# Will this change to a Trainium2 kernel pass its check?

The kernel runs 3 model parts in a row (vitl, musicgen, llama1b) on the 8 cores of one Trainium2 chip. It is written with Tile and Bass and kept as a source tree under src/, which a build step joins into one file. The check builds it, runs it in the instruction-level simulator with the race detector on, and compares the outputs with a reference. The source before the change passes.

## The change

~~~diff
--- a/src/common/exchange.py
+++ b/src/common/exchange.py
@@ -26,6 +26,6 @@
         self._arrives(slot + w.h, inc, out)
     def normed(self, w):
         self.gather_half(4, w, w.yn, w.norm)
-    def result(self, w, out, slot):
-        self.gather_half(slot, w, w.top, out)
+    def result(self, w, rows, out, slot):
+        self.gather_half(slot, w, rows, out)
 
--- a/src/common/mlp.py
+++ b/src/common/mlp.py
@@ -1,13 +1,10 @@
 from src.common.mix import send_tile
 from src.common.ops import group, tile
 def up_half(k, s, w, weight, act):
-    for pair in (0, 1):
-        bank = k.banks.of(w.h, pair, 1)
-        for i in (0, 1):
-            m = 2 * pair + i
-            group(k, s, bank[:, 192 * i : 192 * i + 192], [(weight[:, j, 128 * m : 128 * m + 128], w.hT[:, j, :]) for j in range(8)])
-        for i in (0, 1):
-            act(s, w, 2 * pair + i, bank[:, 192 * i : 192 * i + 192])
+    for m in range(4):
+        bank = k.banks.of(w.h, m // 2, m % 2)[:, 0:192]
+        group(k, s, bank, [(weight[:, j, 128 * m : 128 * m + 128], w.hT[:, j, :]) for j in range(8)])
+        act(s, w, m, bank)
 def down_half(k, s, w, weight):
     for t in (0, 1):
         send_tile(k, s, w, t, [(w.hidT[:, m, tile(t)], weight[:, m, :]) for m in range(4)])
--- a/src/common/owner.py
+++ b/src/common/owner.py
@@ -18,24 +18,22 @@
             if t == 1:
                 s.pe(ins)
     return banks
-def top_part(k, s, w, banks, done):
+def top_part(k, s, top, banks, done):
     nc = k.nc
     for i in (1, 0):
         nc.scalar.wait_ge(*done(i))
-        a = s.act(nc.scalar.activation(out=w.top[:, LR[i]], in_=banks[i], func=F.Copy))
-    s.ends(s.act, w.top)
+        a = s.act(nc.scalar.activation(out=top[:, LR[i]], in_=banks[i], func=F.Copy))
+    s.ends(s.act, top)
     return a
-def own_norm(k, s, w, banks, eps, low, meanwhile):
+def own_norm(k, s, w, out, banks, eps, low):
     nc, m = k.nc, w.moments
     nc.vector.wait_ge(s.pe.sem, s.pe.n)
     stat = s.dve(nc.vector.bn_stats(out=m.raw[0:OWN, 0, :], in_=banks[0]))
     pe, act, dve = s.pe, s.act, s.dve
-    top = top_part(k, s, w, banks, lambda i: (pe.sem, pe.n) if i else (dve.sem, stat))
+    top = top_part(k, s, out, banks, lambda i: (pe.sem, pe.n) if i else (dve.sem, stat))
     nc.vector.wait_ge(act.sem, top - 1)
     s.dve(nc.vector.bn_stats(out=m.raw[0:OWN, 1, :], in_=banks[1]))
     r, b = scales(k, s, m, OWN, eps)
-    if meanwhile is not None:
-        meanwhile(s)
     if w.h:
         nc.scalar.wait_ge(s.pool.sem, b)
         s.act(nc.scalar.activation(out=w.yn[:, LEFT], in_=banks[0], func=F.Identity, bias=m.rs[0:OWN, 1:2], scale=m.rs[0:OWN, 0:1]))
@@ -49,24 +47,23 @@
     s.ends(s.act, w.yn)
     if low:
         nc.vector.wait_ge(act.sem, a)
-        s.dve(nc.vector.tensor_tensor(out=w.low[:, LEFT], in0=banks[0], in1=w.top[:, LEFT], op=A.subtract))
-        s.dve(nc.vector.tensor_tensor(out=w.low[:, RIGHT], in0=banks[1], in1=w.top[:, RIGHT], op=A.subtract))
-def own(k, name, w, residual, eps=None, low=False, meanwhile=None):
+        s.dve(nc.vector.tensor_tensor(out=w.low[:, LEFT], in0=banks[0], in1=out[:, LEFT], op=A.subtract))
+        s.dve(nc.vector.tensor_tensor(out=w.low[:, RIGHT], in0=banks[1], in1=out[:, RIGHT], op=A.subtract))
+def own(k, name, w, residual, eps=None, low=False, out=None):
+    out = w.top if out is None else out
     with k.section(name) as s:
         banks = sum_rows(k, s, w, residual)
         if eps is None:
             pe, n = s.pe, s.pe.n
-            top_part(k, s, w, banks, lambda i: (pe.sem, n))
-            if meanwhile is not None:
-                meanwhile(s)
+            top_part(k, s, out, banks, lambda i: (pe.sem, n))
         else:
-            own_norm(k, s, w, banks, eps, low, meanwhile)
+            own_norm(k, s, w, out, banks, eps, low)
             s.until(s.dve, *w.moments.all())
             s.until(s.pool, *w.moments.all(), k.consts.power)
             s.until(s.act, w.moments.rs)
         for count in (s.act, s.dve):
             s.until(count, k.banks.of(w.h, 0, 0), k.banks.of(w.h, 0, 1))
         s.until(s.pe, *w.recv, k.consts.sel)
-        s.until(s.dve, *([w.low, w.top] if low else []))
-        s.until(s.pe, *k.tensors_of(*(x for pair in residual for x in pair), but=[w.top, w.low] if low else [w.top]))
+        s.until(s.dve, *([w.low, out] if low else []))
+        s.until(s.pe, *k.tensors_of(*(x for pair in residual for x in pair), but=[out, w.low] if low else [out]))
 
--- a/src/musicgen/attn.py
+++ b/src/musicgen/attn.py
@@ -2,11 +2,10 @@
 from src.common.mix import mix_half
 from src.common.project import q_and_k, values
 from src.common.softmax import softmax_half
-def heads(k, p, h, flip=True):
+def heads(k, p, h):
     w = k.half[h]
     with k.section(f"mg_heads{h}") as s:
-        if flip:
-            flip_half(k, s, w)
+        flip_half(k, s, w)
         flipped(k, s, w)
         hT = lambda j: w.hT[:, j, :]
         q_and_k(k, s, w, hT, p.wq, p.wk, p.bias[:, 0:1], p.bias[:, 1:2])
--- a/src/musicgen/cross.py
+++ b/src/musicgen/cross.py
@@ -3,17 +3,19 @@
 from src.common.project import q_and_k
 from src.common.softmax import softmax_half
 from src.musicgen.config import SOURCE
-def rows(k, p, h, flip=True):
-    w, nc = k.half[h], k.nc
-    with k.section(f"mg_cross_rows{h}") as s:
-        if flip:
-            flip_half(k, s, w)
+def query(k, p, h):
+    w = k.half[h]
+    with k.section(f"mg_query{h}") as s:
+        flip_half(k, s, w)
         flipped(k, s, w)
         q_and_k(k, s, w, lambda j: w.hT[:, j, :], p.cq, None, p.cbias[:], None)
-        nc.tensor.wait_ge(s.dve.sem, s.dve.n)
+        s.until(s.pe, p.cq)
+        s.until(s.dve, w.qT, p.cbias, k.banks.of(h, 0, 1))
+def rows(k, p, h):
+    w = k.half[h]
+    with k.section(f"mg_cross_rows{h}") as s:
         softmax_half(k, s, w, lambda t: [(p.kT, SOURCE)])
-        s.until(s.pe, p.cq, p.kT)
-        s.until(s.dve, p.cbias)
+        s.until(s.pe, p.kT)
 def mix(k, p, h):
     w = k.half[h]
     with k.section(f"mg_cross_mix{h}") as s:
--- a/src/musicgen/mlp.py
+++ b/src/musicgen/mlp.py
@@ -1,11 +1,10 @@
 from src.common.flip import flip_half, flipped
 from src.common.mlp import down_half, up_half
 from src.common.ops import F
-def up(k, p, h, flip=True):
+def up(k, p, h):
     w, nc = k.half[h], k.nc
     with k.section(f"mg_up{h}") as s:
-        if flip:
-            flip_half(k, s, w)
+        flip_half(k, s, w)
         flipped(k, s, w)
         def act(s, w, m, bank):
             nc.scalar.wait_ge(s.pe.sem, s.pe.n)
@@ -13,7 +12,7 @@
         up_half(k, s, w, p.up, act)
         s.ends(s.act, w.hidT)
         s.until(s.pe, p.up)
-        s.until(s.act, p.ubias, k.banks.of(h, 0, 1), k.banks.of(h, 1, 1))
+        s.until(s.act, p.ubias, *k.banks.half(h))
 def down(k, p, h):
     w = k.half[h]
     with k.section(f"mg_down{h}") as s:
--- a/src/musicgen/own.py
+++ b/src/musicgen/own.py
@@ -1,11 +1,11 @@
 from src.common.owner import own
 from src.musicgen.config import EPS
-def after_attention(k, p, h, meanwhile=None):
+def after_attention(k, p, h, before):
     w = k.half[h]
-    own(k, f"mg_own{h}", w, [(k.consts.ident[0:24, 0:24], w.top)], EPS, low=True, meanwhile=meanwhile)
-def after_cross(k, p, h, meanwhile=None):
+    own(k, f"mg_own{h}", w, [(k.consts.ident[0:24, 0:24], before)], EPS, low=True)
+def after_cross(k, p, h):
     w, eye = k.half[h], k.consts.ident[0:24, 0:24]
-    own(k, f"mg_own_cross{h}", w, [(eye, w.top), (eye, w.low)], EPS, low=True, meanwhile=meanwhile)
+    own(k, f"mg_own_cross{h}", w, [(eye, w.top), (eye, w.low)], EPS, low=True)
 def result(k, p, h):
     w, eye = k.half[h], k.consts.ident[0:24, 0:24]
     own(k, f"mg_out{h}", w, [(eye, w.top), (eye, w.low)])
--- a/src/musicgen/prepare.py
+++ b/src/musicgen/prepare.py
@@ -21,9 +21,6 @@
     return [([p.wq, p.wk, p.wv], p.vec, "b_a", p.bias, None), ([p.cq], p.vec, "b_c", p.cbias, None)]
 def later_products(p):
     return [([p.up], p.vec, "b_m", p.ubias, None)]
-def heads(k, p):
-    fold.scale(k, "mg_scale_a", [p.wq, p.wk, p.wv], p.vec, "g_a")
-def later(k, p):
-    fold.scale(k, "mg_scale_c", [p.cq], p.vec, "g_c")
-    fold.scale(k, "mg_scale_m", [p.up], p.vec, "g_m")
+def scale(k, p, name, gain):
+    fold.scale(k, f"mg_scale_{name}", [getattr(p, name)], p.vec, gain)
 
--- a/src/schedule.py
+++ b/src/schedule.py
@@ -41,9 +41,8 @@
     first, second = k.half
     x, llama = k.x, l.loads()
     enter(k, v, m, l, llama)
-    for h in (0, 1):
-        vitl_attn.rows(k, v, h)
     for w in k.half:
+        vitl_attn.rows(k, v, w.h)
         vitl_attn.mix(k, v, w.h)
         x.scatter_half(w)
     fold.products(k, "vitl_fold", [vitl_mlp.products(v)], 3)
@@ -55,40 +54,50 @@
         vitl_own.after_attention(k, v, w.h)
         x.normed(w)
     consts.preload(k, F.Sigmoid)
-    fold.products(k, "mg_fold", mg_prepare.products(m), 3)
-    fold.biases(k, "mg_fold_out", mg_prepare.products(m), 3)
-    mg_prepare.source(k, m)
+    fold.products(k, "mg_fold", mg_prepare.products(m), 7)
     k.stream.pump(m.loads()[9:], "mg_load_mlp", behind=[second.norm])
-    for w in k.half:
-        vitl_mlp.up(k, v, w.h)
-        vitl_mlp.down(k, v, w.h)
-        x.scatter_half(w)
-    mg_prepare.heads(k, m)
+    vitl_mlp.up(k, v, 0)
+    vitl_mlp.down(k, v, 0)
+    x.scatter_half(first)
+    fold.biases(k, "mg_fold_out", mg_prepare.products(m), 7)
+    mg_prepare.scale(k, m, "wq", "g_a")
+    vitl_mlp.up(k, v, 1)
+    mg_prepare.scale(k, m, "wk", "g_a")
+    vitl_mlp.down(k, v, 1)
+    x.scatter_half(second)
+    mg_prepare.scale(k, m, "wv", "g_a")
     for w in k.half:
         vitl_own.result(k, v, w.h)
         x.normed(w)
     consts.preload(k, F.Exp)
+    mg_prepare.source(k, m)
+    for w in k.half:
+        x.result(w, v.y[w.h], w.rows, 6)
     k.stream.pump(llama[0:2], "llama_load0", behind=[second.norm])
-    for h in (0, 1):
-        mg_attn.heads(k, m, h)
-        mg_attn.rows(k, m, h)
-    for w in k.half:
-        mg_attn.mix(k, m, w.h)
-        x.scatter_half(w)
-    for w in k.half:
-        x.result(w, w.rows, 6)
+    mg_attn.heads(k, m, 0)
+    mg_attn.rows(k, m, 0)
+    mg_attn.heads(k, m, 1)
+    mg_attn.mix(k, m, 0)
+    x.scatter_half(first)
+    mg_attn.rows(k, m, 1)
     fold.products(k, "mg_fold_m", mg_prepare.later_products(m), 3)
     fold.biases(k, "mg_fold_m_out", mg_prepare.later_products(m), 3)
-    mg_prepare.later(k, m)
+    mg_prepare.scale(k, m, "cq", "g_c")
+    mg_attn.mix(k, m, 1)
+    x.scatter_half(second)
     for w in k.half:
-        mg_own.after_attention(k, m, w.h)
+        mg_own.after_attention(k, m, w.h, v.y[w.h])
         x.normed(w)
     k.stream.pump(llama[2:4], "llama_load2", behind=[second.norm])
-    for h in (0, 1):
-        mg_cross.rows(k, m, h)
-    for w in k.half:
-        mg_cross.mix(k, m, w.h)
-        x.scatter_half(w)
+    mg_cross.query(k, m, 0)
+    mg_cross.rows(k, m, 0)
+    mg_cross.query(k, m, 1)
+    mg_cross.mix(k, m, 0)
+    x.scatter_half(first)
+    mg_cross.rows(k, m, 1)
+    mg_prepare.scale(k, m, "up", "g_m")
+    mg_cross.mix(k, m, 1)
+    x.scatter_half(second)
     store(k, outs[0], 0, first.rows)
     store(k, outs[0], 1, second.rows)
     for w in k.half:
@@ -102,18 +111,18 @@
     mg_mlp.up(k, m, 1)
     l.vec.widen()
     mg_own.result(k, m, 0)
-    x.result(first, first.rows1, 4)
+    x.result(first, first.top, first.rows1, 4)
     mg_mlp.down(k, m, 1)
     x.scatter_half(second)
     consts.preload(k, F.Silu)
+    llama_rows.pick(k, l)
     k.stream.pump(llama[6:12], "llama_load6", behind=[first.rows1])
     llama_rows.flip(k, l)
-    llama_rows.pick(k, l)
     store(k, outs[1], 0, first.rows1)
     llama_rows.scale(k, l)
     llama_gate.gate(k, l)
     mg_own.result(k, m, 1)
-    x.result(second, second.rows1, 4)
+    x.result(second, second.top, second.rows1, 4)
     store(k, outs[1], 1, second.rows1)
     for q in (0, 1):
         llama_down.down(k, l, q)
--- a/src/vitl/mlp.py
+++ b/src/vitl/mlp.py
@@ -10,11 +10,10 @@
         s.dve(k.nc.vector.tensor_scalar(out=p.bgate[:], in0=p.bup[:], scalar1=GATE, scalar2=None, op0=A.mult))
         s.until(s.dve, p.bup, p.bgate)
     fold.scale(k, "vitl_scale", [p.up], p.vec, "g_m")
-def up(k, p, h, flip=True):
+def up(k, p, h):
     w, nc, freed = k.half[h], k.nc, {}
     with k.section(f"vitl_up{h}") as s:
-        if flip:
-            flip_half(k, s, w)
+        flip_half(k, s, w)
         flipped(k, s, w)
         def act(s, w, m, bank):
             gate = p.gate[m % 2]
@@ -22,16 +21,13 @@
             if m >= 2:
                 nc.scalar.wait_ge(s.dve.sem, freed[m - 2])
             n = s.act(nc.scalar.activation(out=gate[:], in_=bank, func=F.Sigmoid, bias=p.bgate[:, m : m + 1], scale=GATE))
-            if m % 2:
-                nc.vector.wait_ge(s.act.sem, n)
-                for i in (m - 1, m):
-                    src = k.banks.of(w.h, m // 2, 1)[:, 192 * (i % 2) : 192 * (i % 2) + 192]
-                    freed[i] = s.dve(nc.vector.scalar_tensor_tensor(out=w.hidT[:, i, :], in0=src, scalar=p.bup[:, i : i + 1], in1=p.gate[i % 2][:], op0=A.add, op1=A.mult))
+            nc.vector.wait_ge(s.act.sem, n)
+            freed[m] = s.dve(nc.vector.scalar_tensor_tensor(out=w.hidT[:, m, :], in0=bank, scalar=p.bup[:, m : m + 1], in1=gate[:], op0=A.add, op1=A.mult))
         up_half(k, s, w, p.up, act)
         s.ends(s.dve, w.hidT)
         s.until(s.pe, p.up)
         s.until(s.act, p.bgate)
-        s.until(s.dve, p.bup, *p.gate, k.banks.of(h, 0, 1), k.banks.of(h, 1, 1))
+        s.until(s.dve, p.bup, *p.gate, *k.banks.half(h))
 def down(k, p, h):
     w = k.half[h]
     with k.section(f"vitl_down{h}") as s:
--- a/src/vitl/own.py
+++ b/src/vitl/own.py
@@ -4,7 +4,7 @@
 def after_attention(k, p, h):
     eye, ones = k.consts.ident[0:24, 0:24], k.consts.ones[:]
     own(k, f"vitl_own{h}", k.half[h], [(eye, p.xown[h]), (ones, p.bo)], EPS, low=True)
-def result(k, p, h, meanwhile=None):
+def result(k, p, h):
     w, eye = k.half[h], k.consts.ident[0:24, 0:24]
-    own(k, f"vitl_out{h}", w, [(eye, w.top), (eye, w.low), (k.consts.ones[:], p.bdown)], NEXT_EPS, meanwhile=meanwhile)
+    own(k, f"vitl_out{h}", w, [(eye, w.top), (eye, w.low), (k.consts.ones[:], p.bdown)], NEXT_EPS, out=p.y[h])
 
--- a/src/vitl/plan.py
+++ b/src/vitl/plan.py
@@ -14,6 +14,7 @@
         self.n = [entry(f"xn{c}", [128, 1024]) for c in range(3)]
         self.hT = entry("xT", [128, 8, 384])
         self.xown = [entry(f"xown{h}", [OWN, 1024]) for h in (0, 1)]
+        self.y = [a.place("vitl_entry", f"vitl_y{h}", [OWN, 1024], BF16, at=2048 * h) for h in (0, 1)]
         self.bo, self.bdown = entry("vitl_bo", [1, 1024]), entry("vitl_bdown", [1, 1024])
         self.gate = [a.place("flipT", f"vitl_gate{t}", [128, 192], F32, at=1536 * t) for t in (0, 1)]
         self.moments = [Moments(k, "vitl_entry", f"mx{c}") for c in range(3)]
~~~

## Review

The diff reorders src/schedule.py heavily, puts vitl_y into the vitl_entry region and changes the banks that up_half uses. To begin from the largest hunk: in what order does the old schedule issue sections, and what stands around the moved calls?

~~~text
$ cat -n src/schedule.py | sed -n '1,80p'
1	import concourse.bass as bass
2	from concourse import mybir
3	from src.common import consts, fold
4	from src.common.core import Core
5	from src.common.exchange import Exchange
6	from src.common.ops import BF16, F
7	from src.common.stream import Stream
8	from src.common.work import Half
9	from src.llama1b import down as llama_down
10	from src.llama1b import gate as llama_gate
11	from src.llama1b import rows as llama_rows
12	from src.llama1b.plan import Plan as LlamaPlan
13	from src.musicgen import attn as mg_attn
14	from src.musicgen import cross as mg_cross
15	from src.musicgen import mlp as mg_mlp
16	from src.musicgen import own as mg_own
17	from src.musicgen import prepare as mg_prepare
18	from src.musicgen.plan import Plan as MgPlan
19	from src.vitl import attn as vitl_attn
20	from src.vitl import enter as vitl_enter
21	from src.vitl import mlp as vitl_mlp
22	from src.vitl import own as vitl_own
23	from src.vitl.plan import Plan as VitlPlan
24	E = mybir.EngineType
25	def store(k, out, h, rows):
26	    for t in (0, 1):
27	        at = 96 * (2 * h + t)
28	        k.nc.sync.dma_start(out=out[at : at + 96, :], in_=rows[:, t, :])
29	def run(tc, ins, outs):
30	    k = Core(tc, ins, outs)
31	    k.ds = bass.ds
32	    k.stream = Stream(k)
33	    k.half = [Half(k, h) for h in (0, 1)]
34	    k.flipT = [k.arena.place("flipT", f"flipT{t}", [128, 768], BF16) for t in (0, 1)]
35	    v, m, l = VitlPlan(k), MgPlan(k), LlamaPlan(k)
36	    k.x = Exchange(k, [t for w in k.half for t in (*w.recv, w.norm, w.rows, w.rows1)])
37	    with tc.manual_schedule(engines={E.Activation, E.DVE, E.Pool, E.SP}):
38	        stages(k, v, m, l, outs)
39	    k.x.close()
40	def stages(k, v, m, l, outs):
41	    first, second = k.half
42	    x, llama = k.x, l.loads()
43	    enter(k, v, m, l, llama)
44	    for h in (0, 1):
45	        vitl_attn.rows(k, v, h)
46	    for w in k.half:
47	        vitl_attn.mix(k, v, w.h)
48	        x.scatter_half(w)
49	    fold.products(k, "vitl_fold", [vitl_mlp.products(v)], 3)
50	    v.vec.widen()
51	    m.vec.widen()
52	    fold.biases(k, "vitl_fold_out", [vitl_mlp.products(v)], 3)
53	    vitl_mlp.prepare(k, v)
54	    for w in k.half:
55	        vitl_own.after_attention(k, v, w.h)
56	        x.normed(w)
57	    consts.preload(k, F.Sigmoid)
58	    fold.products(k, "mg_fold", mg_prepare.products(m), 3)
59	    fold.biases(k, "mg_fold_out", mg_prepare.products(m), 3)
60	    mg_prepare.source(k, m)
61	    k.stream.pump(m.loads()[9:], "mg_load_mlp", behind=[second.norm])
62	    for w in k.half:
63	        vitl_mlp.up(k, v, w.h)
64	        vitl_mlp.down(k, v, w.h)
65	        x.scatter_half(w)
66	    mg_prepare.heads(k, m)
67	    for w in k.half:
68	        vitl_own.result(k, v, w.h)
69	        x.normed(w)
70	    consts.preload(k, F.Exp)
71	    k.stream.pump(llama[0:2], "llama_load0", behind=[second.norm])
72	    for h in (0, 1):
73	        mg_attn.heads(k, m, h)
74	        mg_attn.rows(k, m, h)
75	    for w in k.half:
76	        mg_attn.mix(k, m, w.h)
77	        x.scatter_half(w)
78	    for w in k.half:
79	        x.result(w, w.rows, 6)
80	    fold.products(k, "mg_fold_m", mg_prepare.later_products(m), 3)
~~~

Those lines gave the old order: the mg_fold products and biases (lines 58-59) ran before vitl_mlp.up, with a last argument of 3; the diff passes 7 and puts vitl up and down between products and biases. What does that argument select, and which bank or tile carries the products until the biases section?

~~~text
$ grep -rnE '.*' src/common/fold.py
1:from src.common.ops import A, group
2:def products(k, name, parts, bank):
3:    bank = k.banks[bank]
4:    with k.section(name) as s:
5:        col = 0
6:        for weights, vec, bias, out, more in parts:
7:            for w in weights:
8:                for m in range(w.shape[2] // 128):
9:                    group(k, s, bank[:, col : col + 1], [(w[:, j, 128 * m : 128 * m + 128], vec.bf16(bias)[:, j : j + 1]) for j in range(8)])
10:                    col += 1
11:            s.until(s.pe, *weights, vec.raw)
12:        s.until(s.pe, bank)
13:def biases(k, name, parts, bank):
14:    nc, bank, col = k.nc, k.banks[bank], 0
15:    with k.section(name) as s:
16:        for weights, vec, bias, out, more in parts:
17:            src = bank[:, col : col + out.shape[1]]
18:            col += out.shape[1]
19:            if more is None:
20:                s.dve(nc.vector.tensor_copy(out=out[:], in_=src))
21:            else:
22:                s.dve(nc.vector.tensor_tensor(out=out[:], in0=src, in1=more, op=A.add))
23:                s.until(s.dve, *k.tensors_of(more))
24:            s.ends(s.dve, out)
25:        s.until(s.dve, bank)
26:def scale(k, name, weights, vec, gain):
27:    with k.section(name) as s:
28:        for w in weights:
29:            for j in range(8):
30:                s.dve(k.nc.vector.tensor_scalar(out=w[:, j, :], in0=w[:, j, :], scalar1=vec[gain][:, j : j + 1], scalar2=None, op0=A.mult))
31:            s.ends(s.dve, w)
32:        s.until(s.dve, vec.wide)
~~~

Line 3 of src/common/fold.py shows that the argument is an index into k.banks, and biases reads the same index at line 14. With 7 now live across vitl_mlp.up and vitl_mlp.down, who else uses k.banks.of?

~~~text
$ grep -rnE 'banks\b|class Banks|def of|def half|4 \* h|return self\.' src
src/vitl/mlp.py:28:                    src = k.banks.of(w.h, m // 2, 1)[:, 192 * (i % 2) : 192 * (i % 2) + 192]
src/vitl/mlp.py:34:        s.until(s.dve, p.bup, *p.gate, k.banks.of(h, 0, 1), k.banks.of(h, 1, 1))
src/vitl/enter.py:1:from src.common.banks import b16
src/vitl/enter.py:39:            warm(k, s, k.banks[2 * c], WARM[c])
src/vitl/enter.py:40:            lo, hi = (b16(k.banks[2 * c + i]) for i in (0, 1))
src/vitl/enter.py:53:        s.until(s.dve, p.hT, p.first.wide, *k.banks.t[0:6:2])
src/vitl/enter.py:54:        s.until(s.act, p.hT, p.first.wide, *k.banks.t[1:6:2])
src/vitl/enter.py:60:            warm(k, s, k.banks.of(h, 0, 1), HEADS_WARM)
src/vitl/enter.py:64:        s.until(s.dve, w.qT, w.kT, p.cols.wide, k.banks.of(h, 0, 1))
src/vitl/enter.py:65:        s.until(s.act, w.v, k.banks.of(h, 1, 1))
src/musicgen/mlp.py:16:        s.until(s.act, p.ubias, k.banks.of(h, 0, 1), k.banks.of(h, 1, 1))
src/musicgen/attn.py:15:        s.until(s.dve, w.qT, w.kT, p.bias, k.banks.of(h, 0, 1))
src/musicgen/attn.py:16:        s.until(s.act, w.v, k.banks.of(h, 1, 1))
src/musicgen/prepare.py:1:from src.common.banks import b16
src/musicgen/prepare.py:5:    nc, bank = k.nc, k.banks[3]
src/common/flip.py:1:from src.common.banks import b16
src/common/flip.py:6:    warm(k, s, k.banks.of(w.h, 0, 0), FLIP[w.h])
src/common/flip.py:8:        bank = b16(k.banks.of(w.h, t, 0))
src/common/flip.py:20:    s.ends(s.dve, w.hT, k.banks.of(w.h, 0, 0))
src/common/flip.py:21:    s.ends(s.act, w.hT, k.banks.of(w.h, 1, 0))
src/common/mix.py:1:from src.common.banks import b16
src/common/mix.py:9:    warm(k, s, k.banks.of(w.h, 0, 1), MIX[w.h])
src/common/mix.py:12:        bank, vs = k.banks.of(w.h, t, 1), values(t)
src/common/mix.py:14:            r = slice(64 * head, 64 * head + 64)
src/common/mix.py:28:    bank, n = b16(k.banks.of(w.h, t, 0)), vs[0][1]
src/common/mix.py:41:    left, right = k.banks.of(w.h, t, 0), k.banks.of(w.h, t, 1)
src/common/norm.py:8:        return self.raw, self.mv, self.rs
src/common/owner.py:8:    banks = [k.banks.of(w.h, 0, i)[0:OWN, :] for i in (0, 1)]
src/common/owner.py:9:    for bank, cols in zip(banks, LR):
src/common/owner.py:13:        warm(k, s, k.banks.of(w.h, 1, 0), OWN_WARM[w.h])
src/common/owner.py:14:        s.until(s.pe, k.banks.of(w.h, 1, 0))
src/common/owner.py:16:        for bank, cols in zip(banks, LR):
src/common/owner.py:20:    return banks
src/common/owner.py:21:def top_part(k, s, w, banks, done):
src/common/owner.py:25:        a = s.act(nc.scalar.activation(out=w.top[:, LR[i]], in_=banks[i], func=F.Copy))
src/common/owner.py:28:def own_norm(k, s, w, banks, eps, low, meanwhile):
src/common/owner.py:31:    stat = s.dve(nc.vector.bn_stats(out=m.raw[0:OWN, 0, :], in_=banks[0]))
src/common/owner.py:33:    top = top_part(k, s, w, banks, lambda i: (pe.sem, pe.n) if i else (dve.sem, stat))
src/common/owner.py:35:    s.dve(nc.vector.bn_stats(out=m.raw[0:OWN, 1, :], in_=banks[1]))
src/common/owner.py:41:        s.act(nc.scalar.activation(out=w.yn[:, LEFT], in_=banks[0], func=F.Identity, bias=m.rs[0:OWN, 1:2], scale=m.rs[0:OWN, 0:1]))
(93 lines in all)
~~~

The k.banks object is built with the core: what arithmetic turns (h, t, n) into an index in the file of that name?

~~~text
$ cat -n src/common/banks.py | sed -n '1,30p'
1	from src.common.ops import BF16, F32
2	class Banks:
3	    def __init__(self, nc):
4	        self.t = [nc.alloc_psum_tensor(f"bank{i}", [128, 512], F32) for i in range(8)]
5	    def of(self, half, tile, i):
6	        return self.t[4 * half + 2 * tile + i]
7	    def half(self, half):
8	        return self.t[4 * half : 4 * half + 4]
9	    def __getitem__(self, i):
10	        return self.t[i]
11	def b16(bank):
12	    return bank[:].bitcast(BF16)
~~~

Lines 5-8 of src/common/banks.py give 4*1 + 2*1 + 1 = 7, so bank 7 is of(1,1,1), while half 0 holds banks 0 to 3. Next, the diff places vitl_y0 and vitl_y1 at 0 and 2048 of vitl_entry: which tiles of the vitl plan lie in that region?

~~~text
$ cat -n src/vitl/plan.py | sed -n '1,30p'
1	from src.common.norm import Moments
2	from src.common.ops import BF16, F32, OWN
3	from src.common.vectors import Columns, Vectors, over_channels
4	class Plan:
5	    def __init__(self, k):
6	        a, ins = k.arena, k.ins
7	        i = self.ins = {n.removeprefix("vitl_"): ins[n] for n in ins if n.startswith("vitl_")}
8	        self.wq, self.wk, self.wv = (a.place(f"vitl_{n}", f"vitl_{n}", [128, 8, 128], BF16) for n in ("wq", "wk", "wv"))
9	        self.wo = a.place("vitl_wo", "vitl_wo", [128, 1024], BF16)
10	        self.up = a.place("vitl_up", "vitl_up", [128, 8, 512], BF16)
11	        self.down = a.place("vitl_down", "vitl_down", [128, 4, 1024], BF16)
12	        entry = lambda name, shape, dtype=BF16: a.place("vitl_entry", name, shape, dtype)
13	        self.x = [entry(f"x{c}", [128, 1024]) for c in range(3)]
14	        self.n = [entry(f"xn{c}", [128, 1024]) for c in range(3)]
15	        self.hT = entry("xT", [128, 8, 384])
16	        self.xown = [entry(f"xown{h}", [OWN, 1024]) for h in (0, 1)]
17	        self.bo, self.bdown = entry("vitl_bo", [1, 1024]), entry("vitl_bdown", [1, 1024])
18	        self.gate = [a.place("flipT", f"vitl_gate{t}", [128, 192], F32, at=1536 * t) for t in (0, 1)]
19	        self.moments = [Moments(k, "vitl_entry", f"mx{c}") for c in range(3)]
20	        c = over_channels
21	        self.first = Vectors(k, "vitl", [("g_a", c(i["g_a"][:])), ("b_a", c(i["b_a"][:]))])
22	        self.vec = Vectors(k, "vitl_m", [("g_m", c(i["g_m"][:])), ("b_m", c(i["b_m"][:]))])
23	        self.cols = Columns(k, "vitl", [(n, i[b][:].unsqueeze(0)) for n, b in (("bq", "b_q"), ("bk", "b_k"), ("bv", "b_v"), ("bup", "b_up"))])
24	        self.bup = a.place("const", "vitl_up_bias", [128, 4], F32)
25	        self.bgate = a.place("const", "vitl_gate_bias", [128, 4], F32)
26	    def loads(self):
27	        i = self.ins
28	        t = lambda n: i[n][:, :].rearrange("(p j) e -> p j e", j=8)
29	        return [(self.wk, t("w_k")), (self.wq, t("w_q")), (self.wv, t("w_v")), (self.wo, i["w_o"][:, :]), (self.up, t("w_up")),
30	                (self.bo, i["b_o"][:].unsqueeze(0)), (self.down, i["w_down"][:, :].rearrange("(m p) e -> p m e", p=128)),
~~~

From the same hunk of src/vitl/plan.py, vitl_y lives in the region vitl_entry; by src/schedule.py it must now survive until mg_own reads it. Who else places tiles in vitl_entry?

~~~text
$ grep -rnE 'vitl_entry|class Arena|def place|def region|def section|def until|def ends|at=|Region|bottom|arena\b' src
src/vitl/plan.py:6:        a, ins = k.arena, k.ins
src/vitl/plan.py:12:        entry = lambda name, shape, dtype=BF16: a.place("vitl_entry", name, shape, dtype)
src/vitl/plan.py:18:        self.gate = [a.place("flipT", f"vitl_gate{t}", [128, 192], F32, at=1536 * t) for t in (0, 1)]
src/vitl/plan.py:19:        self.moments = [Moments(k, "vitl_entry", f"mx{c}") for c in range(3)]
src/musicgen/plan.py:5:        a, ins = k.arena, k.ins
src/musicgen/plan.py:12:        self.mem = a.place("vitl_entry", "mem", [128, 768], BF16)
src/musicgen/plan.py:13:        self.memT = a.place("vitl_entry", "memT", [128, 6, 128], BF16)
src/schedule.py:34:    k.flipT = [k.arena.place("flipT", f"flipT{t}", [128, 768], BF16) for t in (0, 1)]
src/common/norm.py:4:        self.raw = k.arena.place(region, f"{name}_raw", [128, 2, 6], F32)
src/common/norm.py:5:        self.mv = k.arena.place(region, f"{name}_mv", [128, 2], F32)
src/common/norm.py:6:        self.rs = k.arena.place(region, f"{name}_rs", [128, 2], F32)
src/common/arena.py:33:PLAN["vitl_entry"] = PLAN["llama_down"]
src/common/arena.py:38:class Arena:
src/common/arena.py:41:    def place(self, region, name, shape, dtype, at=None):
src/common/work.py:5:        place, self.h = k.arena.place, h
src/common/work.py:6:        tiles = lambda region, name: [place(region, f"{name}{2 * h + t}", [TILE, 1024], BF16, at=(2 * h + t) * 2048) for t in (0, 1)]
src/common/work.py:16:        self.probs = [place("probs", f"probs{2 * h + t}", [TILE, 2, 384], BF16, at=(2 * h + t) * 1536) for t in (0, 1)]
src/common/work.py:17:        self.hidT = place("probs", f"hidT{h}", [128, 4, HALF], BF16, at=3072 * h)
src/common/work.py:19:        self.yn = place("send", f"yn{h}", [OWN, 1024], BF16, at=4096 * h)
src/common/core.py:2:from src.common.arena import Arena
src/common/core.py:23:    def ends(self, count, *tensors):
src/common/core.py:25:    def until(self, count, *tensors):
src/common/core.py:37:        self.arena, self.banks = Arena(tc.nc), Banks(tc.nc)
src/common/core.py:40:    def section(self, name):
src/common/consts.py:5:        place = lambda name, shape, dtype=BF16: k.arena.place("const", name, shape, dtype)
src/common/vectors.py:6:        self.raw = k.arena.place("const", f"{layer}_raw", [128, width], BF16)
src/common/vectors.py:7:        self.wide = k.arena.place("const", f"{layer}_wide", [128, width], F32)
src/common/vectors.py:29:        self.row = k.arena.place("vitl_entry", f"{layer}_row", [1, width], BF16)
src/common/vectors.py:30:        self.wide = k.arena.place("const", f"{layer}_columns", [128, width // 128], F32)
src/common/exchange.py:18:            out, rows, remote_sem=self.cc.sems[slot], repeat="R i f -> S (R i) f")
src/common/exchange.py:25:            out[:], rows[:], remote_sem=self.cc.sems[slot + w.h], repeat="R (t i) f -> S (R i) t f", sizes={"t": 2})
src/build.py:3:The modules import each other as usual, by full path: "from src.common.arena import place", "from src.common import arena".
src/build.py:181:    def place(name):
src/llama1b/plan.py:6:        a, ins = k.arena, k.ins
src/llama1b/plan.py:8:        pieces = lambda n, shape: [a.place(f"llama_{n}", f"llama_{n}{i}", shape, BF16, at=8192 * i) for i in range(4)]
src/llama1b/plan.py:16:        self.y = [a.place("probs", f"l_y{q}", [12, 1024], BF16, at=0) if q == 0 else hid("y1", [12, 1024]) for q in (0, 1)]
~~~

src/common/arena.py:33 makes vitl_entry the same region as llama_down, and src/musicgen/plan.py:12-13 places mem and memT there. How does place lay out tiles with and without at, and do x0 and x1 (src/vitl/plan.py:13) lie where vitl_y now lies?

~~~text
$ cat -n src/common/arena.py | sed -n '1,60p'
1	from src.common.ops import BF16, F32
2	SIZE = {BF16: 2, F32: 4}
3	BASE, END = 16512, 229344
4	KB = 1024
5	WEIGHTS = {
6	    "vitl_wq": 2 * KB, "vitl_wk": 2 * KB, "vitl_wv": 2 * KB, "vitl_wo": 2 * KB,
7	    "vitl_up": 8 * KB, "vitl_down": 8 * KB,
8	    "mg_wq": 2 * KB, "mg_wk": 2 * KB, "mg_wv": 2 * KB, "mg_wo": 2 * KB,
9	    "mg_cq": 2 * KB, "mg_ck": 1536, "mg_cv": 1536, "mg_co": 2 * KB,
10	    "mg_up": 8 * KB, "mg_down": 8 * KB,
11	    "llama_gate": 32 * KB, "llama_up": 32 * KB, "llama_down": 32 * KB,
12	}
13	WORK = {
14	    "norm": 4 * 2 * KB,
15	    "hT": 2 * 3 * KB,
16	    "send": 4 * 2 * KB,
17	    "recv": 4 * 2 * KB,
18	    "probs": 4 * 1536,
19	    "flipT": 2 * 1536,
20	    "heads": 3840,
21	    "own": 4 * 2 * KB,
22	    "const": 4 * KB,
23	}
24	def _ends(start, sizes):
25	    out = {}
26	    for name, size in sizes.items():
27	        out[name] = (start, start + size)
28	        start += size
29	    return out, start
30	PLAN, _w = _ends(0, WEIGHTS)
31	_work, _top = _ends(_w, WORK)
32	PLAN |= _work
33	PLAN["vitl_entry"] = PLAN["llama_down"]
34	PLAN["vitl_rows"] = (PLAN["llama_down"][0] + 6 * KB, PLAN["llama_down"][0] + 14 * KB)
35	PLAN["mg_rows"] = (PLAN["mg_wq"][0], PLAN["mg_wo"][1])
36	PLAN["llama_hid"] = (PLAN["vitl_up"][0], PLAN["vitl_down"][1])
37	assert BASE + _top <= END, BASE + _top - END
38	class Arena:
39	    def __init__(self, nc):
40	        self.nc, self.used = nc, {}
41	    def place(self, region, name, shape, dtype, at=None):
42	        lo, hi = PLAN[region]
43	        size = SIZE[dtype]
44	        for n in shape[1:]:
45	            size *= n
46	        if at is None:
47	            at = self.used.get(region, 0)
48	            self.used[region] = at + (size + 31) // 32 * 32
49	        assert lo + at + size <= hi, (region, name, at, size, hi - lo)
50	        return self.nc.alloc_sbuf_tensor_at(name, list(shape), dtype, offset=BASE + lo + at)
~~~

src/common/core.py:23-40 holds ends, until and section, which the reordered sections and shared banks rely on. What do they declare?

~~~text
$ cat -n src/common/core.py | sed -n '1,80p'
1	from concourse import mybir
2	from src.common.arena import Arena
3	from src.common.banks import Banks
4	ENGINES = ("pe", "act", "dve", "pool", "sp")
5	SETS = 8
6	class Count:
7	    def __init__(self, sem):
8	        self.sem, self.n = sem, 0
9	    def __call__(self, ins, by=1):
10	        ins.then_inc(self.sem, by)
11	        self.n += by
12	        return self.n
13	class Section:
14	    def __init__(self, core, name):
15	        self.core, self.name, self.done, self.last = core, name, {}, []
16	        turn = core.turn % SETS
17	        core.turn += 1
18	        self.counts = self.pe, self.act, self.dve, self.pool, self.sp = [Count(s) for s in core.sets[turn]]
19	    def __enter__(self):
20	        self.guard = self.core.tc.tile_critical(name=self.name, done=self.done)
21	        self.guard.__enter__()
22	        return self
23	    def ends(self, count, *tensors):
24	        self.done.setdefault((count.sem, count.n), []).extend(t[:] for t in tensors)
25	    def until(self, count, *tensors):
26	        self.last.append((count, tensors))
27	    def rest(self, *tensors):
28	        self.last += [(count, tensors) for count in self.counts]
29	    def __exit__(self, *exc):
30	        for count, tensors in [*self.last, *((count, ()) for count in self.counts)]:
31	            if count.n:
32	                self.done.setdefault((count.sem, count.n), []).extend(t[:] for t in tensors)
33	        return self.guard.__exit__(*exc)
34	class Core:
35	    def __init__(self, tc, ins, outs):
36	        self.tc, self.nc, self.ins, self.outs = tc, tc.nc, ins, outs
37	        self.arena, self.banks = Arena(tc.nc), Banks(tc.nc)
38	        self.sets = [[tc.alloc_semaphore(f"s{i}_{e}") for e in ENGINES] for i in range(SETS)]
39	        self.turn = 0
40	    def section(self, name):
41	        return Section(self, name)
42	    def tensors_of(self, *views, but=()):
43	        found = {v.tensor.name: v.tensor for v in (x[:] for x in views)}
44	        for t in but:
45	            found.pop(t[:].tensor.name, None)
46	        return list(found.values())
~~~

By the rule of src/common/arena.py:47-50, x0 and x1 take bytes 0 to 4096, where vitl_y0 and vitl_y1 now lie; vitl_rows begins at 6 KB and mg_rows covers mg_wq to mg_wo. core.py:16-32 reuses 8 semaphore sets and hands completion counts to the guard, but not how the guard orders overlaps. The diff issues x.result before mg_attn: which slots and semaphores do its gathers share with normed and scatter_half?

~~~text
$ cat -n src/common/exchange.py | sed -n '1,50p'
1	GROUP = [list(range(8))]
2	SLOTS = 8
3	class Exchange:
4	    def __init__(self, core, outs):
5	        self.core = core
6	        self.guard = core.tc.collective(replica_groups=GROUP, sems=SLOTS, shared_outs=[o[:] for o in outs])
7	        self.cc = self.guard.__enter__()
8	    def close(self):
9	        self.guard.__exit__(None, None, None)
10	    def _arrives(self, slot, inc, out):
11	        self.cc.wait_inc(self.cc.sems[slot], inc, acquire=[out[:]])
12	    def scatter(self, slot, part, out, rows=12):
13	        inc = self.cc.remote_dma_broadcast_einops(
14	            out[:], part[:], remote_sem=self.cc.sems[slot], rearrange="R (S i) f -> S (R i) f", sizes={"i": rows})
15	        self._arrives(slot, inc, out)
16	    def gather(self, slot, rows, out):
17	        inc = self.cc.remote_dma_broadcast_einops(
18	            out, rows, remote_sem=self.cc.sems[slot], repeat="R i f -> S (R i) f")
19	        self._arrives(slot, inc, out)
20	    def scatter_half(self, w):
21	        for t in (0, 1):
22	            self.scatter(2 * w.h + t, w.send[t], w.recv[t])
23	    def gather_half(self, slot, w, rows, out):
24	        inc = self.cc.remote_dma_broadcast_einops(
25	            out[:], rows[:], remote_sem=self.cc.sems[slot + w.h], repeat="R (t i) f -> S (R i) t f", sizes={"t": 2})
26	        self._arrives(slot + w.h, inc, out)
27	    def normed(self, w):
28	        self.gather_half(4, w, w.yn, w.norm)
29	    def result(self, w, out, slot):
30	        self.gather_half(slot, w, w.top, out)
~~~

exchange.py:25-30 shows each gather counting on slot + w.h, so the new result call keeps slots 6 and 7, away from normed's 4 and 5. Open hazards: a llama load over vitl_y, pick moved before flip and the llama_load6 pump, source moved, bank reuse, w.hT or w.qT overwritten. What do pick and flip read and write?

~~~text
$ grep -rnE 'place\(|pieces|def (pick|flip|scale|loads|hid)|return|for .* in .*range|until|ends|rest\(|wait_ge|dma|pool|flipT|rows|\(self\.(gate|up|down)' src/llama1b
src/llama1b/down.py:9:            pairs = [(k.consts.odd8[:, t, :], p.rows[:, t, cols]) for t in (0, 1)]
src/llama1b/down.py:10:            pairs += [(p.hidT[:, m, :], p.down[m // 2][:, m % 2, at]) for m in range(8)]
src/llama1b/down.py:15:                nc.scalar.wait_ge(s.pe.sem, n)
src/llama1b/down.py:18:                nc.vector.wait_ge(s.pe.sem, n)
src/llama1b/down.py:20:        s.until(s.pe, p.rows, p.hidT, *p.down, k.consts.odd8)
src/llama1b/down.py:21:        s.until(s.act, p.send[q], k.banks[2 * q])
src/llama1b/down.py:22:        s.until(s.dve, p.send[q], k.banks[2 * q + 1])
src/llama1b/down.py:30:                nc.scalar.wait_ge(s.pe.sem, n)
src/llama1b/down.py:33:                nc.vector.wait_ge(s.pe.sem, n)
src/llama1b/down.py:35:        s.until(s.pe, p.recv[q], k.consts.sel12)
src/llama1b/down.py:36:        s.until(s.act, p.y[q], k.banks[4 + 2 * q])
src/llama1b/down.py:37:        s.until(s.dve, p.y[q], k.banks[5 + 2 * q])
src/llama1b/rows.py:3:def pick(k, p):
src/llama1b/rows.py:5:        k.nc.sync.dma_start(out=p.picked[48 * t : 48 * t + 48, :], in_=p.rows[1:96:2, t, :])
src/llama1b/rows.py:6:def flip(k, p):
src/llama1b/rows.py:11:            for j in range(4):
src/llama1b/rows.py:12:                n = group(k, s, bank[:, ROWS * j : ROWS * j + ROWS], [(p.rows[:, t, 4 * q + j :: 8], k.consts.odd[:, t, :]) for t in (0, 1)])
src/llama1b/rows.py:13:            (nc.vector if q == 0 else nc.scalar).wait_ge(s.pe.sem, n)
src/llama1b/rows.py:15:                for j in range(4):
src/llama1b/rows.py:22:        s.ends(s.dve, p.hT)
src/llama1b/rows.py:23:        s.ends(s.act, p.hT)
src/llama1b/rows.py:24:        s.until(s.pe, p.rows, k.consts.odd)
src/llama1b/rows.py:25:        s.until(s.dve, p.vec.wide, k.banks[0])
src/llama1b/rows.py:26:        s.until(s.act, p.vec.wide, k.banks[1])
src/llama1b/rows.py:27:def scale(k, p):
src/llama1b/rows.py:31:        nc.vector.wait_ge(s.act.sem, n)
src/llama1b/rows.py:33:        nc.gpsimd.wait_ge(s.dve.sem, n)
src/llama1b/rows.py:34:        s.pool(nc.gpsimd.tensor_tensor(out=p.scale[:, 2:3], in0=p.scale[:, 1:2], in1=k.consts.power[0:ROWS, :], op=A.pow))
src/llama1b/rows.py:35:        s.until(s.act, p.picked, p.act)
src/llama1b/rows.py:36:        s.until(s.pool, k.consts.power, p.scale)
src/llama1b/gate.py:8:        for i in range(16):
src/llama1b/gate.py:13:        nc.scalar.wait_ge(s.pe.sem, n)
src/llama1b/gate.py:16:            nc.vector.wait_ge(s.act.sem, a)
src/llama1b/gate.py:18:            nc.tensor.wait_ge(s.dve.sem, d)
src/llama1b/gate.py:20:            for m in range(4):
src/llama1b/gate.py:24:            nc.vector.wait_ge(s.pe.sem, n)
src/llama1b/gate.py:26:        s.until(s.pe, p.hT, p.hid, *p.gate, *p.up, k.consts.ident)
src/llama1b/gate.py:27:        s.until(s.act, p.scale)
src/llama1b/gate.py:28:        s.until(s.dve, p.act, p.hidT, p.scale, *k.banks.t[0:4])
src/llama1b/plan.py:8:        pieces = lambda n, shape: [a.place(f"llama_{n}", f"llama_{n}{i}", shape, BF16, at=8192 * i) for i in range(4)]
(51 lines in all)
~~~

rows.py:3-12 shows that pick copies p.rows to p.picked by a sync DMA and that flip reads p.rows by group; the lines did not show the load order. src/llama1b/plan.py:8 puts pieces at 8192*i. Which pieces are llama[0:2] and llama[2:4], could they cover vitl_y before mg_own reads it, and where do rows and picked lie?

~~~text
$ cat -n src/llama1b/plan.py | sed -n '1,45p'
1	from src.common.ops import BF16, F32
2	from src.common.vectors import Vectors, over_channels
3	from src.llama1b.config import ROWS
4	class Plan:
5	    def __init__(self, k):
6	        a, ins = k.arena, k.ins
7	        self.ins = {n.removeprefix("llama1b_"): ins[n] for n in ins if n.startswith("llama1b_")}
8	        pieces = lambda n, shape: [a.place(f"llama_{n}", f"llama_{n}{i}", shape, BF16, at=8192 * i) for i in range(4)]
9	        self.gate, self.up, self.down = pieces("gate", [128, 4, 1024]), pieces("up", [128, 4, 1024]), pieces("down", [128, 2, 2048])
10	        hid = lambda name, shape, dtype=BF16: a.place("llama_hid", f"l_{name}", shape, dtype)
11	        self.hT = hid("hT", [128, 16, ROWS])
12	        self.hid = hid("hid", [ROWS, 1024])
13	        self.hidT = hid("hidT", [128, 8, ROWS])
14	        self.act = hid("act", [ROWS, 1024], F32)
15	        self.picked = hid("picked", [ROWS, 1024])
16	        self.y = [a.place("probs", f"l_y{q}", [12, 1024], BF16, at=0) if q == 0 else hid("y1", [12, 1024]) for q in (0, 1)]
17	        self.scale = a.place("const", "l_scale", [ROWS, 4], F32)
18	        w = k.half[0]
19	        self.rows, self.send, self.recv, self.all = w.rows1, w.send, w.recv, w.norm
20	        g = self.ins["g_m"]
21	        self.vec = Vectors(k, "llama", [("g0", over_channels(g[0:1024])), ("g1", over_channels(g[1024:2048]))])
22	    def wide(self, name):
23	        w = self.ins[name]
24	        for half in (0, 1):
25	            rows = w[1024 * half : 1024 * half + 1024, :].rearrange("(p j) e -> p j e", j=8)
26	            for q in (0, 4):
27	                yield rows[:, q : q + 4, :]
28	    def loads(self):
29	        rows = self.ins["w_down"][:, :].rearrange("(m p) e -> p m e", p=128)
30	        both = [x for pair in zip(zip(self.gate, self.wide("w_gate")), zip(self.up, self.wide("w_up"))) for x in pair]
31	        return both + [(t, rows[:, 2 * i : 2 * i + 2, :]) for i, t in enumerate(self.down)]
~~~

llama1b/plan.py:30-31 puts the eight gate and up pieces first and down last, so loads 0 to 3 miss vitl_entry; picked lies in llama_hid, rows is rows1 of half 0. Still open: source moved behind the scales. Where do its kT, values, mem and memT lie, and which banks does it use?

~~~text
$ grep -rnE 'place\(|kT|cvs|mem|bank|until|ends|wait_ge|softmax_half|mix_half|flipT' src/musicgen
src/musicgen/cross.py:2:from src.common.mix import mix_half
src/musicgen/cross.py:4:from src.common.softmax import softmax_half
src/musicgen/cross.py:13:        nc.tensor.wait_ge(s.dve.sem, s.dve.n)
src/musicgen/cross.py:14:        softmax_half(k, s, w, lambda t: [(p.kT, SOURCE)])
src/musicgen/cross.py:15:        s.until(s.pe, p.cq, p.kT)
src/musicgen/cross.py:16:        s.until(s.dve, p.cbias)
src/musicgen/cross.py:20:        mix_half(k, s, w, lambda t: [(p.v, SOURCE)], p.co, p.zero[:])
src/musicgen/cross.py:21:        s.until(s.pe, p.v)
src/musicgen/mlp.py:10:        def act(s, w, m, bank):
src/musicgen/mlp.py:11:            nc.scalar.wait_ge(s.pe.sem, s.pe.n)
src/musicgen/mlp.py:12:            s.act(nc.scalar.activation(out=w.hidT[:, m, :], in_=bank, func=F.Gelu_apprx_tanh, bias=p.ubias[:, m : m + 1], scale=1.0))
src/musicgen/mlp.py:14:        s.ends(s.act, w.hidT)
src/musicgen/mlp.py:15:        s.until(s.pe, p.up)
src/musicgen/mlp.py:16:        s.until(s.act, p.ubias, k.banks.of(h, 0, 1), k.banks.of(h, 1, 1))
src/musicgen/attn.py:2:from src.common.mix import mix_half
src/musicgen/attn.py:4:from src.common.softmax import softmax_half
src/musicgen/attn.py:14:        s.until(s.pe, p.wq, p.wk, p.wv)
src/musicgen/attn.py:15:        s.until(s.dve, w.qT, w.kT, p.bias, k.banks.of(h, 0, 1))
src/musicgen/attn.py:16:        s.until(s.act, w.v, k.banks.of(h, 1, 1))
src/musicgen/attn.py:20:        before = [(k.half[0].kT, 192)] if h else []
src/musicgen/attn.py:21:        softmax_half(k, s, w, lambda t: before + [(w.kT, 96 * t + 96)], causal=True)
src/musicgen/attn.py:22:        s.until(s.pe, w.kT, *([k.half[0].kT] if h else []))
src/musicgen/attn.py:26:        mix_half(k, s, w, lambda t: [(k.half[c // 2].v[:, c % 2, :], 96) for c in range(2 * h + t + 1)], p.wo, p.bias[:, 2:3])
src/musicgen/attn.py:27:        s.until(s.pe, *(k.half[i].v for i in range(h + 1)))
src/musicgen/plan.py:7:        self.wq, self.wk, self.wv, self.cq = (a.place(f"mg_{n}", f"mg_{n}", [128, 8, 128], BF16) for n in ("wq", "wk", "wv", "cq"))
src/musicgen/plan.py:8:        self.ck, self.cv = (a.place(f"mg_{n}", f"mg_{n}", [128, 6, 128], BF16) for n in ("ck", "cv"))
src/musicgen/plan.py:9:        self.wo, self.co = (a.place(f"mg_{n}", f"mg_{n}", [128, 1024], BF16) for n in ("wo", "co"))
src/musicgen/plan.py:10:        self.up = a.place("mg_up", "mg_up", [128, 8, 512], BF16)
src/musicgen/plan.py:11:        self.down = a.place("mg_down", "mg_down", [128, 4, 1024], BF16)
src/musicgen/plan.py:12:        self.mem = a.place("vitl_entry", "mem", [128, 768], BF16)
src/musicgen/plan.py:13:        self.memT = a.place("vitl_entry", "memT", [128, 6, 128], BF16)
src/musicgen/plan.py:14:        self.kT = a.place("heads", "mem_kT", [128, 128], BF16)
src/musicgen/plan.py:15:        self.v = a.place("heads", "mem_v", [128, 128], BF16)
src/musicgen/plan.py:16:        self.bias = a.place("const", "mg_bias", [128, 3], F32)
src/musicgen/plan.py:17:        self.cbias = a.place("const", "mg_cbias", [128, 1], F32)
src/musicgen/plan.py:18:        self.ubias = a.place("const", "mg_ubias", [128, 4], F32)
src/musicgen/plan.py:19:        self.zero = a.place("const", "mg_zero", [128, 1], F32)
src/musicgen/plan.py:25:        return [(self.mem, i["mem"][:, :]), (self.ck, t("w_ck", 6)), (self.cv, t("w_cv", 6)),
src/musicgen/prepare.py:1:from src.common.banks import b16
src/musicgen/prepare.py:5:    nc, bank = k.nc, k.banks[3]
(52 lines in all)
~~~

The last lines put mem_kT and mem_v in heads and mem and memT in vitl_entry, placed without at, so after the vitl tiles there; prepare.py:5 uses bank 3. They did not show what source declares. How the guard treats overlaps and reused semaphore sets, and the inside of flipped, q_and_k and softmax_half, stay unread. Does the changed kernel pass the check?

## Verdict

1. The change keeps ViT's result in vitl_y, moves sections, moves mg_fold to bank 7 and gives each up group its own bank.
2. Memory: arena.py:47-50 and vitl/plan.py:13 put x0 and x1 at bytes 0 to 4096, now also vitl_y. bdown, mem and memT are allocated after xn and xT, so higher. vitl_rows starts at 6 KB. llama1b/plan.py:30-31 loads gate and up pieces first, so llama[0:4] cannot cover vitl_y before mg_own reads it. Closed among these tiles.
3. Fold: fold.py:12 and 25 declare bank 7 at the end of each of the two sections and reserve nothing between them; banks.py:6 makes it of(1,1,1), and vitl up and down of half 0, with banks 0 to 3, stand between. Bank 3 for mg_fold_m falls between rows(1) and mix(1), and half 0 has been mixed. Folds still precede the scales of the same weights.
4. Up: of(h,0,0) and of(h,1,0) were flip's (flip.py:20-21). The groups read hT, copied from those banks; the diff declares all four banks. That flipped waits for both copies is likely, unread.
5. Exchange: ViT's result call keeps slots 6 and 7; normed has 4 and 5 (exchange.py:25-28), which MusicGen's result calls share, before and after the change. Within the ViT and MusicGen parts, recv of half h is reused after that half's norm has arrived.
6. pick and flip both read rows1; picked lies in llama_hid.
7. The greatest risk, open: the guard's ordering of overlaps and of the 8 reused semaphore sets (core.py:16), and the query/rows split. attn.py has the same split; this likely holds.

Forecast: passes.

## The check

~~~text
tile_stack_vitl_musicgen_llama1b.py: 38 modules, 1213 lines
Relative error of output 0 in the simulator: 3.859e-03
Relative error of output 1 in the simulator: 5.946e-03
Relative error of output 2 in the simulator: 6.979e-03
1 passed
~~~

## What the pass rests on

The changed kernel passed, with relative errors of 3.859e-03, 5.946e-03 and 6.979e-03, so the verdict held; the unread guard and helpers remain unread. The choice of bank 7 for mg_fold seems to carry most, because vitl up and down of half 0 now run before the biases are read. src/common/mix.py:41 takes banks of(h,t,0) and of(h,t,1) for the down products: which columns and partitions does this function write?

~~~text
$ cat -n src/common/mix.py | sed -n '36,60p'
36	        return s.act.sem, s.act(nc.scalar.activation(out=k.flipT[t][0:n, 0:cols], in_=bank[0:n, 0:cols], func=F.Copy))
37	    nc.vector.wait_ge(s.pe.sem, p)
38	    return s.dve.sem, s.dve(nc.vector.tensor_copy(out=k.flipT[t][0:n, 0:cols], in_=bank[0:n, 0:cols]))
39	def send_tile(k, s, w, t, pairs):
40	    nc = k.nc
41	    left, right = k.banks.of(w.h, t, 0), k.banks.of(w.h, t, 1)
42	    for bank, cols in ((left, LEFT), (right, RIGHT)):
43	        for i, (lhsT, rhs) in enumerate(pairs):
44	            ins = nc.tensor.matmul(bank[0:TILE, :], lhsT=lhsT, rhs=rhs[:, cols], start=i == 0, stop=i == len(pairs) - 1)
45	        n = s.pe(ins)
46	    nc.scalar.wait_ge(s.pe.sem, n - 1)
47	    s.act(nc.scalar.activation(out=w.send[t][:, LEFT], in_=left[0:TILE, :], func=F.Copy))
48	    nc.vector.wait_ge(s.pe.sem, n)
49	    s.dve(nc.vector.tensor_copy(out=w.send[t][:, RIGHT], in_=right[0:TILE, :]))
50	    s.ends(s.act, w.send[t], left)
51	    s.ends(s.dve, w.send[t], right)
~~~

Lines 41-45 of src/common/mix.py show the down products filling all columns of of(h,t,0) and of(h,t,1) on rows 0 to TILE, so for half 0 and tile 1 the right bank is bank 3. With mg_fold's products and biases both put back on bank 3 in the changed order, does the check fail, and in which outputs?

Bank 7 keeps the folded MusicGen biases (wq, wk, wv, and cq) in PSUM from mg_fold to mg_fold_out while vitl_mlp.up and down of half 0 run on banks 0 to 3. On bank 3, group m = 3 of up overwrites columns 0 to 191 and send_tile for t = 1 overwrites the whole width on rows 0 to TILE. mg_fold_out then copies leftovers of the MLP into p.bias and p.cbias. The sections are still ordered and the bytes written through the same bank tensor, so the kernel should run to its end and give wrong MusicGen and Llama outputs, with the ViT output intact.

~~~diff
--- a/src/schedule.py
+++ b/src/schedule.py
@@ -54,12 +54,12 @@
         vitl_own.after_attention(k, v, w.h)
         x.normed(w)
     consts.preload(k, F.Sigmoid)
-    fold.products(k, "mg_fold", mg_prepare.products(m), 7)
+    fold.products(k, "mg_fold", mg_prepare.products(m), 3)
     k.stream.pump(m.loads()[9:], "mg_load_mlp", behind=[second.norm])
     vitl_mlp.up(k, v, 0)
     vitl_mlp.down(k, v, 0)
     x.scatter_half(first)
-    fold.biases(k, "mg_fold_out", mg_prepare.products(m), 7)
+    fold.biases(k, "mg_fold_out", mg_prepare.products(m), 3)
     mg_prepare.scale(k, m, "wq", "g_a")
     vitl_mlp.up(k, v, 1)
     mg_prepare.scale(k, m, "wk", "g_a")
~~~

Wrong values are likely: the run should complete without a race or deadlock, output 0 should stay near 3.859e-03, and outputs 1 and likely 2 should miss the tolerance because the MusicGen query, key and value biases are MLP leftovers.

~~~text
tile_stack_vitl_musicgen_llama1b.py: 38 modules, 1213 lines
Relative error of output 0 in the simulator: 3.859e-03
Relative error of output 1 in the simulator: 7.490e-01
Relative error of output 2 in the simulator: 7.593e-01
E   AssertionError: relative error 7.489710e-01 > 2e-2 in output 1
E   assert 0.7489710437097482 < 0.02
1 failed
~~~

## Why

In src/schedule.py the change puts vitl_mlp.up and down of half 0 between mg_fold, which leaves its products in PSUM, and mg_fold_out, which copies them into the MusicGen biases. By src/common/banks.py:5-8 half 0 has banks 0 to 3 and bank 7 belongs to half 1, so the products outlast that work. With both calls on bank 3, outputs 1 and 2 had relative errors of 7.490e-01 and 7.593e-01, while output 0 stayed at 3.859e-03. That run isolates the bank choice; the other moves were not tested singly. In these runs the folded products held where nothing else wrote their bank before the biases were copied, and were lost where half 0's MLP wrote it in between.

Read before the verdict: src/schedule.py:1-80, src/common/banks.py:1-30, src/vitl/plan.py:1-30, src/common/arena.py:1-60, src/common/core.py:1-80, src/common/exchange.py:1-50, src/llama1b/plan.py:1-45.
